# Will this change to a Trainium2 kernel pass its check?

The kernel runs 3 model parts in a row (ast, sdxl, stablelm) on the 8 cores of one Trainium2 chip. It is written with Tile and Bass and kept as a source tree under src/, which a build step joins into one file. The check builds it, runs it in the instruction-level simulator with the race detector on, and compares the outputs with a reference. The source before the change passes.

## The change

~~~diff
--- a/src/ast/attention.py
+++ b/src/ast/attention.py
@@ -10,7 +10,7 @@
     share(k, p, Norm(EPS, g, b, NORM_BANKS, GROUPS, grouped=GROUP), x, filler, buffer=p.hTq)
     p.ones = zero_row(k, p.Q) if i else 0
     k.warm(1, k.arena.banks[5])
-    kqv(k, p, Split(f"ast{i}", HEADS, CHUNKS, BANKS, START, q_on_act=True, bias=lambda b: cols.by_layer("b_kq", i, b), warm=1), hooks)
+    kqv(k, p, Split(f"ast{i}", HEADS, CHUNKS, BANKS, START, q_on_act=True, bias=lambda b: cols.by_layer("b_kq", i, b), warm=(2, 1)[i]), hooks)
 def out(k, p, i, filler, meanwhile=None):
     nc = k.nc
     k.loaded(f"b_o{i}", nc.vector)
--- a/src/ast/config.py
+++ b/src/ast/config.py
@@ -10,5 +10,5 @@
 EPS = 1e-5
 HEADS = Heads(3)
 BANKS = ((0, 1, 2), (4, 5, 6), (0, 1, 3))
-START = ("v", "v", "q", "own", "v", "v", "v", "far", "v", "row")
+START = ("q", "own", "v", "v", "v", "far", "v", "row")
 
--- a/src/ast/layer.py
+++ b/src/ast/layer.py
@@ -6,7 +6,7 @@
 from src.common.dims import HEAD, OWN
 from src.common.norm import measure
 from src.sdxl import memory
-def run(k, p, warm, more_loads, stages, sdxl):
+def run(k, p, warm, constants, more_loads, stages, sdxl):
     nc = k.nc
     clear_qk(k, p.Q, p.K, p.V, slice(0, HEADS.units))
     loaded = k.loaded("x", nc.vector)
@@ -14,6 +14,7 @@
         measure(k, p.x_in[:, a : a + 384], *loaded)
     k.warm(8, k.arena.banks[5])
     def first_steps():
+        constants()
         ones_row(k, p.K, slice(0, HEADS.units))
         p.x_mark = k.dve, k.dve.tick(nc.vector.tensor_copy(p.x[:, :WIDTH], p.x_in[:]))
     def clear_rest():
--- a/src/common/attend.py
+++ b/src/common/attend.py
@@ -18,9 +18,7 @@
         if u == 0:
             k.stream.window(windows[1], (k.pe, k.pe.at + 8))
         if last:
-            n = ex.sent("past").at // 8
-            ex.send("past", lambda me, to: [(k.ident[:32, 0:1], k.token[:, n : n + 1])], distances=(DIE,))
-            p.got["past"] = ex.got("past")
+            p.got["past"] = ex.past()
     ready = [(k.pool, p.ones), *p.k_marks]
     for eng in (nc.scalar, nc.vector):
         for name in heads.arrivals():
--- a/src/common/exchange.py
+++ b/src/common/exchange.py
@@ -60,6 +60,11 @@
         self.sent(name).expect(counts.pop())
     def got(self, name):
         return self.arrived(name), self.arrived(name).expect(self.due.pop(name))
+    def past(self):
+        k, n = self.k, self.sent("past").at // ENGINES
+        k.dve.wait(self.nc.gpsimd, k.idle_mark)
+        self.send("past", lambda me, to: [(k.idle[:32, 0:1], k.token[:, n : n + 1])], distances=(DIE,))
+        return self.got("past")
     def drain(self, *names):
         for name, tally in self.departures.items():
             if not names or name in names:
--- a/src/common/qkv.py
+++ b/src/common/qkv.py
@@ -11,9 +11,10 @@
         self.k_blocks = (units + 1) // 2
 def kqv(k, p, s, hooks={}):
     units, ex, T, pool = s.heads.units, k.exchange, k.nc.tensor, k.nc.gpsimd
-    p.q_marks = {}
+    p.q_marks, p.flat_marks = {}, {}
     p.got.pop("v", None)
     banks = [k.arena.banks[i] for i in s.kq_banks]
+    p.rest = Rest(k, p, s, banks)
     flat_free = [(k.pe, k.pe.at), ex.left("sum")]
     for slots, got in GROUPS:
         if got in hooks:
@@ -22,7 +23,7 @@
             own(k, p, s, banks)
             spread(k, p, slots[0], [*flat_free, *((tally, mark) for _, tally, mark in p.h_ready)])
             continue
-        if got != "die_b":
+        if got == "pair_a":
             k.warm(s.warm, k.arena.banks[5])
         tally, mark = p.got[got]
         tally.wait(T, mark)
@@ -38,13 +39,14 @@
                 continue
             evacuate(k, p, s, b, banks[b], mark)
             if b == 0:
-                if "past" in p.got:
-                    tally, mark = p.got["past"]
-                    tally.wait(pool, mark)
                 send(k, p, "k0", far_plan(slice(0, 1), K=p.K), (k.dve,))
+        if got == "pair_a":
+            tally, mark = p.got["past"]
+            tally.wait(pool, mark)
+            for _ in range(2):
+                p.rest.step("v")
     p.k_marks = [(k.dve, k.dve.at), (k.act, k.act.at)]
     send(k, p, "k", far_plan(slice(1, units), K=p.K))
-    p.rest = Rest(k, p, s, banks)
 def send(k, p, name, plan, tallies=None):
     for tally in tallies or (k.dve, k.act):
         tally.wait(k.nc.gpsimd, tally.at)
@@ -64,7 +66,7 @@
     for tally, mark in [*ready, (k.pool, k.pool.at)]:
         tally.wait(k.nc.gpsimd, mark)
     k.pool.tick(k.nc.gpsimd.tensor_copy(p.h_flat[:, :, slot * OWN : (slot + 1) * OWN], p.hTq[:, slot]))
-    p.flat_mark = k.pool.at
+    p.flat_marks[slot] = k.pool.at
 def block(k, p, s, b, slots, bank):
     w = k.stream.use(f"{s.layer}_kq")
     a, z = slots[0], slots[-1] + 1
@@ -114,7 +116,7 @@
         units, bank, w = s.heads.units, k.arena.banks[s.v_banks[n]], k.stream.use(f"{s.layer}_v")
         out, middle = bank.ap[:, : units * HEAD], s.chunks // 2
         if half == 0:
-            k.pool.wait(nc.tensor, p.flat_mark)
+            k.pool.wait(nc.tensor, p.flat_marks[min(n + 1, DIE - 1)])
             bank.claim(nc.tensor)
         for c in range(middle * half, s.chunks if half else middle):
             h = p.h_flat[:, c, n * P : (n + 1) * P]
--- a/src/schedule.py
+++ b/src/schedule.py
@@ -32,20 +32,22 @@
         k.stream.window(9)
         a.early.load(nc.scalar)
         nc.scalar.preload_act_table(ACTF.Exp)
-        a.cols.load(nc.sync)
-        q.load_table(k)
+        a.cols.load(nc.scalar)
         k.start_warm()
         identity(k)
         k.norm.start(k)
-        memory.constants(k, s)
+        a.got["past"] = k.exchange.past()
         def warm(n=8):
             k.warm(n, k.arena.banks[2])
+        def constants():
+            q.load_table(k)
+            memory.constants(k, s)
         def more_loads():
             s.cols.load(nc.sync)
             q.cols.load(nc.sync)
             q.load_angles(k, nc.sync)
         stages = [lambda: s.cols.turn(k.arena.banks[6]), *lm_plan.constants(k, q, *k.arena.banks[6:8])]
-        ast.run(k, a, warm, more_loads, stages, s)
+        ast.run(k, a, warm, constants, more_loads, stages, s)
         sdxl.attention(k, s, a.y0, a.x_mark, lambda: ast.gather(k, a, y0_all))
         sdxl.rest(k, s, a.y0, lambda: lm.clear(k, q), lm.in_mlp(k, q), lambda: lm.early_biases(k, q))
         lm.norm(k, q)
--- a/src/sdxl/config.py
+++ b/src/sdxl/config.py
@@ -9,7 +9,7 @@
 Y0_BANKS = ((0, 2, False), (2, 3, True), (3, 4, False), (4, 6, True))
 EPS = 1e-5
 HEADS = Heads(5)
-BANKS = ((0, 1, 2, 3, 6), (5, 4, 6), (0, 1, 2))
-START, LATER = ("v", "v", "own", "q", "far", "v", "row", "v"), (("q",), ("v",), ("v",))
+BANKS = ((0, 1, 2, 3, 6), (4, 5, 4), (0, 1, 2))
+START, LATER = ("v", "v", "own", "q", "far", "v", "row", "v"), (("q",),)
 PIECES = tuple((str(i // 2), 320 * (i % 2), 320 * i, 320) for i in range(4))
 
~~~

## Review

The change moves v steps of Rest into kqv, moves the past signal into Exchange.past, and alters the V banks of sdxl from (5, 4, 6) to (4, 5, 4). What do the lines of src/common/qkv.py show of kqv's order and the past wait?

~~~text
$ cat -n src/common/qkv.py | sed -n '1,80p'
1	from src.common.dims import ACTF, ALU, DIE, HEAD, OWN, P, UNIT
2	from src.common.heads import far_plan
3	GROUPS = (((0,), None), ((1,), "pair_a"), ((2,), "die_a"), ((3,), "die_b"))
4	V_CHUNKS = 3
5	class Split:
6	    def __init__(self, layer, heads, chunks, banks, start, later=(), q_on_act=False, bias=None, warm=0):
7	        self.layer, self.heads, self.chunks, self.bias, self.warm, units = layer, heads, chunks, bias, warm, heads.units
8	        self.kq_banks, self.v_banks, self.half_banks = banks
9	        self.start, self.later, self.q_on_act = start, later, q_on_act
10	        self.contents = [("k", u) for u in range(units)] + [("q", u) for u in range(units)]
11	        self.k_blocks = (units + 1) // 2
12	def kqv(k, p, s, hooks={}):
13	    units, ex, T, pool = s.heads.units, k.exchange, k.nc.tensor, k.nc.gpsimd
14	    p.q_marks = {}
15	    p.got.pop("v", None)
16	    banks = [k.arena.banks[i] for i in s.kq_banks]
17	    flat_free = [(k.pe, k.pe.at), ex.left("sum")]
18	    for slots, got in GROUPS:
19	        if got in hooks:
20	            hooks[got]()
21	        if not got:
22	            own(k, p, s, banks)
23	            spread(k, p, slots[0], [*flat_free, *((tally, mark) for _, tally, mark in p.h_ready)])
24	            continue
25	        if got != "die_b":
26	            k.warm(s.warm, k.arena.banks[5])
27	        tally, mark = p.got[got]
28	        tally.wait(T, mark)
29	        spread(k, p, slots[0], [(tally, mark)])
30	        last = slots is GROUPS[-1][0]
31	        if last:
32	            for eng in (k.nc.vector, k.nc.scalar):
33	                for sent in map(ex.sent, ("k0", "k")):
34	                    sent.wait(eng, sent.at)
35	        for b in range(s.k_blocks):
36	            mark = block(k, p, s, b, slots, banks[b])
37	            if not last:
38	                continue
39	            evacuate(k, p, s, b, banks[b], mark)
40	            if b == 0:
41	                if "past" in p.got:
42	                    tally, mark = p.got["past"]
43	                    tally.wait(pool, mark)
44	                send(k, p, "k0", far_plan(slice(0, 1), K=p.K), (k.dve,))
45	    p.k_marks = [(k.dve, k.dve.at), (k.act, k.act.at)]
46	    send(k, p, "k", far_plan(slice(1, units), K=p.K))
47	    p.rest = Rest(k, p, s, banks)
48	def send(k, p, name, plan, tallies=None):
49	    for tally in tallies or (k.dve, k.act):
50	        tally.wait(k.nc.gpsimd, tally.at)
51	    k.exchange.send(name, plan, distances=(DIE,))
52	    p.got[name] = k.exchange.got(name)
53	def own(k, p, s, banks):
54	    T, last = k.nc.tensor, len(p.h_ready) - 1
55	    for n, (c, tally, mark) in enumerate(p.h_ready):
56	        tally.wait(T, mark)
57	        w = k.stream.use_chunk(f"{s.layer}_kq", c)
58	        for b, bank in enumerate(banks):
59	            if n == 0:
60	                bank.claim(T)
61	            ins = T.matmul(bank.ap[:, :OWN], lhsT=w[:, b * P : (b + 1) * P], rhs=p.hTq[:, 0, c, :], start=n == 0, stop=n == last)
62	    k.pe.tick(ins)
63	def spread(k, p, slot, ready):
64	    for tally, mark in [*ready, (k.pool, k.pool.at)]:
65	        tally.wait(k.nc.gpsimd, mark)
66	    k.pool.tick(k.nc.gpsimd.tensor_copy(p.h_flat[:, :, slot * OWN : (slot + 1) * OWN], p.hTq[:, slot]))
67	    p.flat_mark = k.pool.at
68	def block(k, p, s, b, slots, bank):
69	    w = k.stream.use(f"{s.layer}_kq")
70	    a, z = slots[0], slots[-1] + 1
71	    out = bank.ap[:, a * OWN : z * OWN].rearrange("p (s t) -> p s t", t=OWN)
72	    for c in range(s.chunks):
73	        ins = k.nc.tensor.matmul(out, lhsT=w[:, c, b * P : (b + 1) * P], rhs=p.hTq[:, a:z, c, :], start=c == 0, stop=c == s.chunks - 1)
74	    return k.pe.tick(ins)
75	def evacuate(k, p, s, b, bank, mark, engines=None):
76	    nc = k.nc
77	    for side, (eng, tally) in enumerate(engines or ((nc.vector, k.dve), (nc.scalar, k.act))):
78	        name, u = s.contents[2 * b + side]
79	        rows = slice(side * HEAD, (side + 1) * HEAD)
80	        k.pe.wait(eng, mark)
~~~

Those lines did show kqv's order: group pair_a is slot 1, then die_a and die_b; the past wait stood at line 43 before send k0. Rest itself starts after line 80. What do its steps, claims and waits look like?

~~~text
$ cat -n src/common/qkv.py | sed -n '80,159p'
80	        k.pe.wait(eng, mark)
81	        dst = p.K[0:HEAD, 0, u, :] if name == "k" else p.Q[0:HEAD, u * UNIT : (u + 1) * UNIT]
82	        src, bias = bank.ap[rows, :UNIT], s.bias(b)[rows] if s.bias else None
83	        if eng is nc.vector:
84	            tally.tick(nc.vector.tensor_copy(dst, src) if bias is None else nc.vector.tensor_scalar(dst, src, bias, None, ALU.add))
85	        else:
86	            tally.tick(nc.scalar.copy(dst, src) if bias is None else nc.scalar.activation(dst, src, ACTF.Identity, bias=bias))
87	        if name == "q":
88	            p.q_marks[u] = tally, tally.at
89	        bank.give(tally)
90	class Rest:
91	    def __init__(self, k, p, s, banks):
92	        self.k, self.p, self.s = k, p, s
93	        self.blocks = list(zip(range(s.k_blocks, s.heads.units), banks[s.k_blocks :]))
94	        self.halves = [(n, half) for n in range(V_CHUNKS) for half in range(2)]
95	        self.v_left = k.exchange.left("v")
96	        self.on_sent = None
97	    def step(self, name):
98	        if name == "q":
99	            self.queries()
100	        else:
101	            self.values()
102	        if not (self.blocks or self.halves):
103	            self.p.h_pair_read = (self.k.pe, self.k.pe.at)
104	    def queries(self):
105	        k, s = self.k, self.s
106	        b, bank = self.blocks.pop(0)
107	        mark = block(k, self.p, s, b, range(1, DIE), bank)
108	        evacuate(k, self.p, s, b, bank, mark, 2 * ((k.nc.scalar, k.act) if s.q_on_act else (k.nc.vector, k.dve),))
109	        if not self.blocks:
110	            k.stream.release(f"{s.layer}_kq", mark)
111	    def values(self):
112	        k, p, s, nc = self.k, self.p, self.s, self.k.nc
113	        n, half = self.halves.pop(0)
114	        units, bank, w = s.heads.units, k.arena.banks[s.v_banks[n]], k.stream.use(f"{s.layer}_v")
115	        out, middle = bank.ap[:, : units * HEAD], s.chunks // 2
116	        if half == 0:
117	            k.pool.wait(nc.tensor, p.flat_mark)
118	            bank.claim(nc.tensor)
119	        for c in range(middle * half, s.chunks if half else middle):
120	            h = p.h_flat[:, c, n * P : (n + 1) * P]
121	            ins = nc.tensor.matmul(out, lhsT=h, rhs=w[:, c, :], start=c == 0, stop=c == s.chunks - 1)
122	        if half == 0:
123	            return
124	        k.pe.wait(nc.scalar, k.pe.tick(ins))
125	        self.v_left[0].wait(nc.scalar, self.v_left[1])
126	        k.act.tick(nc.scalar.copy(p.V[:, 0, n, 0:units, 0:HEAD], out.rearrange("p (u e) -> p u e", u=units)))
127	        bank.give(k.act)
128	        k.act.wait(nc.gpsimd, k.act.at)
129	        k.exchange.send("v", far_plan(slice(0, units), V=p.V, chunk=n), distances=(DIE,))
130	        if not self.halves:
131	            k.stream.release(f"{s.layer}_v")
132	            p.v_marks = [(k.act, k.act.at)]
133	            p.got["v"] = k.exchange.got("v")
134	            self.on_sent()
~~~

What do the lines of src/common/exchange.py show of tallies, send, got and departures?

~~~text
$ cat -n src/common/exchange.py | sed -n '1,80p'
1	from concourse import bass
2	from src.common.chip import ARMS, ENGINES, FAR, NEAR, place_of, rank_of
3	from src.common.dims import CORES, DIE
4	from src.common.tally import Tally
5	PORTS = 32
6	class Exchange:
7	    def __init__(self, k):
8	        self.k, self.nc = k, k.nc
9	        self.arrivals, self.departures = {}, {}
10	        self.due = {}
11	    def arrived(self, name):
12	        if name not in self.arrivals:
13	            self.arrivals[name] = Tally(self.k.tc, f"arrived_{name}")
14	        return self.arrivals[name]
15	    def sent(self, name):
16	        if name not in self.departures:
17	            self.departures[name] = Tally(self.k.tc, f"sent_{name}")
18	        return self.departures[name]
19	    def left(self, name):
20	        return self.sent(name), self.sent(name).at
21	    def send(self, name, plan, distances=range(CORES), ends=None):
22	        ends = ends or (lambda d: name)
23	        near, far = [d for d in distances if d < DIE], [d for d in distances if d >= DIE]
24	        if far:
25	            groups = ((NEAR, near), (FAR, far))
26	        elif len(near) > 1:
27	            groups = ((NEAR, near[0::2]), (FAR, near[1::2]))
28	        else:
29	            groups = ((NEAR, near), (FAR, near))
30	        for d in distances:
31	            self.arrived(ends(d))
32	            self.due[ends(d)] = self.due.get(ends(d), 0) + ENGINES * sum(d in group for _, group in groups)
33	        counts, idle = set(), []
34	        for arm in self.nc.gpsimd.switch_core_id(n=ARMS):
35	            me = rank_of(arm)
36	            transfers = []
37	            for mask, group in groups:
38	                pieces = []
39	                for d in group:
40	                    moves = plan(me, me ^ d)
41	                    end = dict(write_sem=self.arrived(ends(d)).sem, **place_of(arm, me ^ d))
42	                    moves = [m for src, dst in moves for m in cut(src, dst)]
43	                    if near == [d]:
44	                        moves = split(moves)[groups.index((mask, group))]
45	                    elif mask == FAR:
46	                        moves = moves[len(moves) // 2 :] + moves[: len(moves) // 2]
47	                    pieces += [([src], [bass.Dst(dst, **end)]) for src, dst in moves]
48	                if pieces:
49	                    transfers.append(bass.RemoteDMATransfer(dma_engine_mask=mask, pieces=pieces))
50	            if transfers:
51	                self.nc.gpsimd.remote_dma_fused(transfers, local_sem=self.sent(name).sem)
52	                counts.add(ENGINES * len(transfers))
53	            else:
54	                idle.append(rank_of(arm))
55	        assert len(counts) == 1, (name, counts)
56	        if idle:
57	            for arm in self.nc.gpsimd.switch_core_id(n=ARMS):
58	                if rank_of(arm) in idle:
59	                    self.nc.gpsimd.sem_inc(self.sent(name).sem, max(counts))
60	        self.sent(name).expect(counts.pop())
61	    def got(self, name):
62	        return self.arrived(name), self.arrived(name).expect(self.due.pop(name))
63	    def drain(self, *names):
64	        for name, tally in self.departures.items():
65	            if not names or name in names:
66	                tally.wait(self.nc.gpsimd, tally.at)
67	def split(moves):
68	    pairs = len(moves) // 2 * 2
69	    out = [moves[0:pairs:2], moves[1:pairs:2]]
70	    for src, dst in moves[pairs:]:
71	        half = src.shape[0] // 2
72	        out[0].append((src[:half], dst[:half]))
73	        out[1].append((src[half:], dst[half:]))
74	    return out
75	def cut(src, dst):
76	    side = dst if "SB" in str(dst.space) else src
77	    first, n = side.start_partition(), side.shape[0]
78	    edges = [0] + [e for e in range(1, n) if (first + e) % PORTS == 0] + [n]
79	    return [(src[a:z], dst[a:z]) for a, z in zip(edges, edges[1:])]
~~~

Rest claims v_banks[n] only at half 0 and sends v after each chunk; Exchange.send has no wait of its own, and left is a snapshot at Rest creation. Hazards named: the v chunk read against h_flat slots, v bank sharing, v/k0 peer overwrite before past, the token index, the idle mark, START counts and h_pair_read. How does src/common/attend.py use past and rest?

~~~text
$ cat -n src/common/attend.py | sed -n '1,80p'
1	from src.common.dims import ACTF, ALU, AXIS, BF16, DIE, HEAD, P, SCALE, UNIT
2	from src.common.heads import mix_plan
3	from src.common.tally import Slot
4	def attend(k, p, heads, windows, after_v=None, gelu=True, v_bias=None):
5	    ex, nc = k.exchange, k.nc
6	    att = Attention(k, heads, p)
7	    k.stream.ahead = 3
8	    def v_sent():
9	        k.stream.window(windows[0], ex.left("v"))
10	        if after_v:
11	            after_v()
12	    def after_unit(u):
13	        ex.drain("k0", "k", "v")
14	        for tally in (k.act, k.dve):
15	            tally.wait(nc.gpsimd, tally.at)
16	        last = u == heads.units - 1
17	        ex.send(heads.arrival(u), mix_plan(heads, u, p.mixT, p.mix_in), distances=range(DIE))
18	        if u == 0:
19	            k.stream.window(windows[1], (k.pe, k.pe.at + 8))
20	        if last:
21	            n = ex.sent("past").at // 8
22	            ex.send("past", lambda me, to: [(k.ident[:32, 0:1], k.token[:, n : n + 1])], distances=(DIE,))
23	            p.got["past"] = ex.got("past")
24	    ready = [(k.pool, p.ones), *p.k_marks]
25	    for eng in (nc.scalar, nc.vector):
26	        for name in heads.arrivals():
27	            ex.sent(name).wait(eng, ex.sent(name).at)
28	    p.rest.on_sent = v_sent
29	    att.run(ready, p, after_unit, v_bias)
30	    for name in heads.arrivals():
31	        p.got[name] = ex.got(name)
32	    if gelu:
33	        nc.scalar.preload_act_table(ACTF.Gelu_apprx_tanh)
34	class Attention:
35	    def __init__(self, k, heads, p):
36	        self.k, self.h = k, heads
37	        self.Q, self.K, self.V, self.mixT, self.PT, self.mixn = p.Q, p.K, p.V, p.mixT, p.PT, p.mixn
38	        b = k.arena.banks
39	        self.s_banks, self.t_banks, self.a_bank, self.r_bank = b[0:4], b[4:6], b[6], b[7]
40	        self.turn_bank = Slot(self.r_bank.ap[:HEAD])
41	        self.turn_bank.credits = list(self.r_bank.credits)
42	        self.nm2, self.nmb, self.recs = p.maxima
43	        self.maxima, self.rows, self.row_read, self.t_marks, self.norm_marks = {}, {}, {}, {}, {}
44	        self.scored = self.exps = 0
45	    def run(self, ready, p, after_unit, v_bias):
46	        self.p, self.far_k, self.after_unit, self.v_bias = p, (p.got["k0"], p.got["k"]), after_unit, v_bias
47	        self.q_marks, rest = p.q_marks, p.rest
48	        last = self.last = self.h.units - 1
49	        steps = [(u, tb, half) for u in range(1, last + 1) for tb in range(3) for half in range(2)]
50	        later = list(rest.s.later)
51	        def meanwhile():
52	            if later:
53	                for name in later.pop(0):
54	                    rest.step(name)
55	        def scores(n=1):
56	            for step in steps[:n]:
57	                self.score(*step)
58	            del steps[:n]
59	        for name in rest.s.start:
60	            if name in ("own", "far"):
61	                for tally, mark in ready:
62	                    tally.wait(self.k.nc.tensor, mark)
63	                for tb in range(3):
64	                    self.half(tb, int(name == "far"))
65	            elif name == "row":
66	                self.row(0, 0)
67	            else:
68	                rest.step(name)
69	        scores(2)
70	        self.block(0, 0, 0)
71	        self.row(0, 1)
72	        self.block(0, 0, 1)
73	        meanwhile()
74	        scores(2)
75	        self.block(0, 1, 0)
76	        self.row(0, 2)
77	        self.block(0, 1, 1)
78	        meanwhile()
79	        scores(2)
80	        self.block(0, 2, 0)
~~~

What does src/schedule.py show around the changed lines?

~~~text
$ cat -n src/schedule.py | sed -n '1,75p'
1	from concourse import mybir
2	from src.ast import layer as ast
3	from src.ast import plan as ast_plan
4	from src.common.chip import rank_of
5	from src.common.consts import identity
6	from src.common.core import Core
7	from src.common.dims import ACTF, BF16, TOKENS
8	from src.common.norm import NormBuffers
9	from src.common.section import hand_over, section
10	from src.sdxl import layer as sdxl
11	from src.sdxl import memory
12	from src.sdxl import plan as sdxl_plan
13	from src.stablelm import layer as lm
14	from src.stablelm import plan as lm_plan
15	from src.stablelm.output import stores
16	def run(tc, ins, outs):
17	    nc = tc.nc
18	    k = Core(tc, ins, outs)
19	    k.norm = NormBuffers(k)
20	    y0_all = nc.dram_tensor("y0_all", [TOKENS, 768], BF16)
21	    y1_all = nc.dram_tensor("y1_all", [TOKENS, 1280], BF16)
22	    a = ast_plan.Plan(k)
23	    s = sdxl_plan.Plan(k, a)
24	    q = lm_plan.Plan(k, s)
25	    rows_out = stores(q, outs[2])
26	    def late():
27	        hand_over(k, y0_all, "y0", ranks=(0,))
28	        hand_over(k, y1_all, "y1", ranks=(0,))
29	    with section(k, "first", apart=(y0_all, y1_all), late=late):
30	        k.stream.add(stream_order(k, a, s, q))
31	        k.stream.ahead = 5
32	        k.stream.window(9)
33	        a.early.load(nc.scalar)
34	        nc.scalar.preload_act_table(ACTF.Exp)
35	        a.cols.load(nc.sync)
36	        q.load_table(k)
37	        k.start_warm()
38	        identity(k)
39	        k.norm.start(k)
40	        memory.constants(k, s)
41	        def warm(n=8):
42	            k.warm(n, k.arena.banks[2])
43	        def more_loads():
44	            s.cols.load(nc.sync)
45	            q.cols.load(nc.sync)
46	            q.load_angles(k, nc.sync)
47	        stages = [lambda: s.cols.turn(k.arena.banks[6]), *lm_plan.constants(k, q, *k.arena.banks[6:8])]
48	        ast.run(k, a, warm, more_loads, stages, s)
49	        sdxl.attention(k, s, a.y0, a.x_mark, lambda: ast.gather(k, a, y0_all))
50	        sdxl.rest(k, s, a.y0, lambda: lm.clear(k, q), lm.in_mlp(k, q), lambda: lm.early_biases(k, q))
51	        lm.norm(k, q)
52	        sdxl.gather(k, s, y1_all)
53	        lm.project(k, q)
54	    store(tc, outs[1][:, :], y1_all[:TOKENS, :])
55	    store(tc, outs[0][:, :], y0_all[:TOKENS, :])
56	    with section(k, "lm", apart=q.rows):
57	        lm.attend(k, q)
58	        for t, _, _ in rows_out:
59	            hand_over(k, q.rows[t], f"lm_y{t}", ranks=(0,), eng=nc.gpsimd if t == 1 else nc.scalar)
60	        k.exchange.drain()
61	    for t, rows, out in rows_out:
62	        store(tc, out, rows, nc.sync if t < 2 else nc.scalar)
63	    print("loads outside the windows:", k.stream.late)
64	def stream_order(k, a, s, q):
65	    return a.items(k, s.memory_items(k)) + sdxl_plan.weights(k) + lm_plan.weights(k)
66	def store(tc, out, src, queue=None):
67	    engines = [mybir.EngineType.SP] + [mybir.EngineType.Activation] * (queue is tc.nc.scalar)
68	    for arm in tc.SwitchCoreId(engines):
69	        if rank_of(arm) == 0:
70	            (queue or tc.nc.sync).dma_start(out=out, in_=src)
~~~

schedule.py shows Core, the plans, then loads, identity and norm.start before ast.run; the START counts give six v steps with the two added. The peer's V may be cleared after its early past. What does src/ast/layer.py order around clear_qk and ones?

~~~text
$ cat -n src/ast/layer.py | sed -n '1,75p'
1	from src.ast.attention import out, qkv
2	from src.ast.config import HEADS, LAYERS, OWN_BLOCKS, WIDTH
3	from src.ast.mlp import mlp
4	from src.common.attend import attend
5	from src.common.consts import clear_qk, ones_row
6	from src.common.dims import HEAD, OWN
7	from src.common.norm import measure
8	from src.sdxl import memory
9	def run(k, p, warm, more_loads, stages, sdxl):
10	    nc = k.nc
11	    clear_qk(k, p.Q, p.K, p.V, slice(0, HEADS.units))
12	    loaded = k.loaded("x", nc.vector)
13	    for a in (0, 384):
14	        measure(k, p.x_in[:, a : a + 384], *loaded)
15	    k.warm(8, k.arena.banks[5])
16	    def first_steps():
17	        ones_row(k, p.K, slice(0, HEADS.units))
18	        p.x_mark = k.dve, k.dve.tick(nc.vector.tensor_copy(p.x[:, :WIDTH], p.x_in[:]))
19	    def clear_rest():
20	        rest = slice(HEADS.units, 5)
21	        clear_qk(k, p.Q, p.K, p.V, rest)
22	        ones_row(k, p.K, rest)
23	    for i in range(LAYERS):
24	        x = p.x_in if i == 0 else p.x
25	        if i == 0:
26	            qkv(k, p, i, x, lambda: (warm(5), p.early.turn(k.arena.banks[0])), dict(pair_a=first_steps, die_a=lambda: p.cols.turn(k.arena.banks[7])))
27	        else:
28	            qkv(k, p, i, x, warm, dict(pair_a=lambda: memory.turn(k, sdxl)))
29	            tally, mark = k.exchange.left("die_b")
30	            tally.wait(nc.sync, mark)
31	            more_loads()
32	        v_bias = lambda u, i=i: p.cols.by_layer("b_v", i, u)[:HEAD]
33	        attend(k, p, HEADS, windows=(22, 0), v_bias=v_bias)
34	        if i == 0:
35	            out(k, p, i, lambda: k.warm(4, k.arena.banks[3]), lambda: k.warm(2, k.arena.banks[3]))
36	        else:
37	            out(k, p, i, lambda: memory.make(k, sdxl, stages[:3]))
38	        if i == 1:
39	            sdxl.load_wide(k, ("b_o",))
40	        if i == 0:
41	            mlp(k, p, i, False, warm, clear_rest)
42	        else:
43	            mlp(k, p, i, True, warm, between={OWN_BLOCKS - 1: lambda: [stage() for stage in stages[3:]]})
44	def gather(k, p, y0_all):
45	    tally, mark = p.x_mark
46	    tally.wait(k.nc.gpsimd, mark)
47	    k.exchange.send("y0", lambda me, to: [(p.y0[:, :], y0_all[me * OWN : (me + 1) * OWN, :])] if to == 0 else [])
48	    k.exchange.got("y0")
~~~

What does src/common/core.py show of warm, idle_mark and the tallies?

~~~text
$ cat -n src/common/core.py | sed -n '1,70p'
1	from src.common.arena import Arena
2	from src.common.dims import BF16, P
3	from src.common.exchange import Exchange
4	from src.common.stream import Stream
5	from src.common.tally import Tally
6	class Core:
7	    def __init__(self, tc, ins, outs):
8	        self.tc, self.nc, self.ins, self.outs = tc, tc.nc, ins, outs
9	        self.pe = Tally(tc, "pe_done")
10	        self.act = Tally(tc, "act_done")
11	        self.dve = Tally(tc, "dve_done")
12	        self.pool = Tally(tc, "pool_done")
13	        self.loads = {}
14	        self.arena = Arena(tc.nc)
15	        self.ident = self.arena.kept("ident", [P, P], BF16)
16	        self.idle = self.arena.kept("idle", [P, 512], BF16)
17	        self.token = self.arena.kept("token", [32, 4], BF16)
18	        self.stream = Stream(self)
19	        self.exchange = Exchange(self)
20	    def start_warm(self):
21	        self.dve.tick(self.nc.vector.memset(self.idle[:], 0.0))
22	        self.idle_mark = self.dve.at
23	    def warm(self, n, bank, cols=512):
24	        nc = self.nc
25	        if not n:
26	            return
27	        self.dve.wait(nc.tensor, self.idle_mark)
28	        bank.claim(nc.tensor)
29	        for _ in range(n):
30	            nc.tensor.matmul(bank.ap[:, :cols], lhsT=self.idle[:, :P], rhs=self.idle[:, :cols], start=True, stop=True)
31	    def side(self, name, out, in_, queue=None):
32	        if name not in self.loads:
33	            self.loads[name] = Tally(self.tc, f"load_{name}")
34	        self.loads[name].tick((queue or self.nc.sync).dma_start(out=out, in_=in_), 16)
35	    def loaded(self, name, *engines):
36	        tally = self.loads[name]
37	        for eng in engines:
38	            tally.wait(eng, tally.at)
39	        return tally, tally.at
~~~

ast/layer.py:11 calls clear_qk once, before the layer loop, and the pair_a hook of layer 0 calls ones_row. Which engines and tallies do the clears of src/common/consts.py use?

~~~text
$ cat -n src/common/consts.py | sed -n '1,75p'
1	from src.common.dims import ALU, BF16, F32, HEAD, P, UNIT
2	def identity(k):
3	    nc, ident = k.nc, k.ident
4	    m = k.pool.tick(nc.gpsimd.memset(ident[:], 1.0))
5	    k.pool.wait(nc.gpsimd, m)
6	    k.pool.tick(
7	        nc.gpsimd.affine_select(
8	            out=ident[:], in_=ident[:], pattern=[[1, P]], compare_op=ALU.is_equal, fill=0.0, base=0, channel_multiplier=-1
9	        )
10	    )
11	    k.ident_mark = k.pool.at
12	class Columns:
13	    def __init__(self, k, name, offset, parts, rows_at):
14	        self.k, self.name, self.parts, self.first = k, f"{name}_cols", parts, {}
15	        total, self.layer_cols = 0, {}
16	        for key, src in parts:
17	            n = max(row + s.shape[0] for row, _, s in src) if isinstance(src, list) else src.shape[-1] // P
18	            self.first[key] = total
19	            self.layer_cols[key] = n // 2
20	            total += n
21	        assert total <= P
22	        self.total = total
23	        self.rows = k.arena.put(f"{name}_rows", [P, P], BF16, rows_at)
24	        self.cols = k.arena.put(f"{name}_cols", [P, total], F32, offset)
25	    def load(self, queue, keys=None):
26	        for key, src in self.parts:
27	            at = self.first[key]
28	            if keys is not None and key not in keys:
29	                continue
30	            if isinstance(src, list):
31	                for row, col, s in src:
32	                    n, m = s.shape
33	                    self.k.side(self.name, self.rows[at + row : at + row + n, col : col + m], s, queue)
34	            else:
35	                n = src.shape[-1] // P
36	                self.k.side(self.name, self.rows[at : at + n, :], src.rearrange("(n p) -> n p", p=P), queue)
37	    def turn(self, bank):
38	        k, nc = self.k, self.k.nc
39	        k.loaded(self.name, nc.tensor)
40	        k.pool.wait(nc.tensor, k.ident_mark)
41	        bank.claim(nc.tensor)
42	        out = bank.ap.bitcast(BF16)[:, : self.total]
43	        m = k.pe.tick(nc.tensor.transpose(out, self.rows[: self.total, :], k.ident[: self.total, : self.total]))
44	        k.pe.wait(nc.vector, m)
45	        m = k.dve.tick(nc.vector.tensor_copy(self.cols[:], out))
46	        bank.give(k.dve)
47	        for eng in (nc.vector, nc.scalar):
48	            k.dve.wait(eng, m)
49	    def by_layer(self, key, layer, n):
50	        at = self.first[key] + 2 * n + layer
51	        return self.cols[:, at : at + 1]
52	    def get(self, key, start=0, n=1):
53	        key, layer = key if key not in self.first else (key, 0)
54	        at = self.first[key] + layer * self.layer_cols[key] + start
55	        return self.cols[:, at : at + n]
56	def clear_qk(k, Q, K, V, units):
57	    nc = k.nc
58	    k.dve.tick(nc.vector.memset(V[:, 0, :, units, HEAD:], 1.0))
59	    k.dve.tick(nc.vector.memset(Q[64:P, units.start * UNIT : units.stop * UNIT], 0.0))
60	    k.dve.tick(nc.vector.memset(K[64:P, :, units], 0.0))
61	def ones_row(k, K, units):
62	    k.dve.wait(k.nc.vector, k.dve.at)
63	    k.dve.tick(k.nc.vector.memset(K[64:65, :, units], 1.0))
64	def zero_row(k, Q):
65	    nc = k.nc
66	    k.pe.wait(nc.gpsimd, k.pe.at)
67	    k.pool.wait(nc.gpsimd, k.pool.at)
68	    return k.pool.tick(nc.gpsimd.memset(Q[64:65], 0.0))
~~~

Bytes of idle, ident and token decide who else may lie there. What does src/common/arena.py show of the placement and of who shares K, V and h_flat?

~~~text
$ cat -n src/common/arena.py | sed -n '1,80p'
1	from src.common.dims import BANK, BF16, F32, P
2	from src.common.tally import Slot
3	RING = 91 * 1024
4	KEPT = RING
5	KEPT_PLAN = dict(
6	    ident=(0, 256),
7	    cols=(256, 1024),
8	    wide=(1280, 9216),
9	    x=(10496, 5120),
10	    memT=(15616, 4096),
11	    b_down=(15616, 2560),
12	    xn=(20736, 2560),
13	    hT=(23296, 1920),
14	    mix_in=(25216, 1920),
15	    stats=(27136, 192),
16	    small=(27328, 64),
17	    nm2=(27392, 64),
18	    nmb=(27456, 64),
19	    recs=(27520, 64),
20	    onehot=(27584, 1024),
21	    nmc=(28608, 64),
22	    nmcT=(28672, 1152),
23	    kvc=(29824, 832),
24	    lm_tables=(30656, 512),
25	    lm_cos=(31168, 384),
26	    lm_sin=(31840, 384),
27	    lm_masks=(32512, 512),
28	    idle=(33024, 1024),
29	    lm_shift=(34048, 32),
30	    token=(34112, 64),
31	)
32	KEPT_BYTES = 34176
33	SHARED = KEPT + KEPT_BYTES
34	SHARED_PLAN = dict(
35	    Q=(0, 3840),
36	    K=(3840, 7680),
37	    V=(11520, 3968),
38	    PT0=(15488, 4608),
39	    PT1=(20096, 4608),
40	    mixT=(24704, 2304),
41	    mixn0=(27008, 384),
42	    mixn1=(27392, 384),
43	    ast_hT=(49920, 4608),
44	    h_flat=(39680, 7680),
45	    sdxl_hTq=(54528, 7680),
46	    scratch=(30336, 2304),
47	    KTc=(33280, 2560),
48	    Vs=(27776, 2560),
49	    Vc=(35840, 3840),
50	    mem=(57600, 4096),
51	    q2=(7680, 3840),
52	    PTc=(39680, 3840),
53	    mix_tok=(27904, 2560),
54	    hT_all=(49920, 7680),
55	    sdxl_part=(21760, 7680),
56	    ast_hid=(39680, 4608),
57	    ast_part=(44288, 1536),
58	    ast_sums=(62208, 1536),
59	    sums_in=(39680, 10240),
60	    hid=(57600, 7680),
61	    act0=(65280, 768),
62	    act1=(66048, 768),
63	    lm_hT=(0, 3840),
64	    lm_xres=(3840, 2048),
65	    lm_K=(5888, 3072),
66	    lm_V=(8960, 2112),
67	    lm_K_far=(11520, 3072),
68	    lm_V_far=(14592, 2112),
69	    lm_Q=(16704, 3072),
70	    lm_wv=(29440, 10240),
71	    lm_cos0=(39680, 384),
72	    lm_cos1=(40064, 384),
73	    lm_sin0=(40448, 384),
74	    lm_sin1=(40832, 384),
75	    lm_PT0=(42752, 1344),
76	    lm_PT1=(44096, 1344),
77	    lm_mixT=(45440, 1536),
78	    lm_y=(46976, 2048),
79	    lm_mix_all=(49920, 6144),
80	    lm_vT=(60672, 1536),
~~~

V clears touch half 0 only (consts.py:58). A V send in the first ast layer now leaves earlier than before. Which start-up tiles does src/ast/plan.py place over V or K?

~~~text
$ cat -n src/ast/plan.py | sed -n '1,80p'
1	from src.ast.config import CHUNKS, DOWN, HEADS, LAYERS, OWN_BLOCKS, UP, WIDTH
2	from src.common.heads import HeadRows, V_COLS
3	from src.common.arena import KEPT, KEPT_PLAN, SHARED, SHARED_PLAN
4	from src.common.consts import Columns
5	from src.common.dims import BF16, DIE, F32, HEAD, OWN, P, UNIT
6	from src.common.stream import Entry, Grouped, Side, rows
7	from src.common.tally import Slot
8	EARLY_KEYS = ("g_a", "b_a")
9	GROUP = 3
10	COLUMN_KEYS = ("g_m", "b_m", "b_up")
11	WIDE_KEYS = ("b_o", "b_down")
12	OWN_HEADS = HEADS.units * HEAD
13	class Early:
14	    def __init__(self, k):
15	        self.k, n = k, len(EARLY_KEYS) * LAYERS * CHUNKS // GROUP
16	        self.rows = k.arena.put("ast_early_rows", [n, GROUP * P], BF16, SHARED + SHARED_PLAN["PT0"][0])
17	        self.cols = k.arena.put("ast_early_cols", [P, GROUP, n], F32, KEPT + KEPT_PLAN["cols"][0])
18	    def load(self, queue):
19	        for i, key in enumerate(EARLY_KEYS):
20	            src = self.k.ins[f"ast_{key}"].rearrange("l (g x) -> (l g) x", x=GROUP * P)
21	            n = src.shape[0]
22	            self.k.side("early", self.rows[n * i : n * (i + 1), :], src, queue)
23	    def turn(self, bank):
24	        k, nc, n = self.k, self.k.nc, self.rows.shape[0]
25	        k.loaded("early", nc.tensor)
26	        k.pool.wait(nc.tensor, k.ident_mark)
27	        bank.claim(nc.tensor)
28	        out = bank.ap.bitcast(BF16)[:, : GROUP * n]
29	        for c in range(GROUP):
30	            ins = nc.tensor.transpose(out[:, c * n : (c + 1) * n], self.rows[:, c::GROUP], k.ident[:n, :n])
31	        k.pe.wait(nc.vector, k.pe.tick(ins))
32	        m = k.dve.tick(nc.vector.tensor_copy(self.cols[:].rearrange("p c n -> p (c n)"), out))
33	        bank.give(k.dve)
34	        for eng in (nc.vector, nc.scalar):
35	            k.dve.wait(eng, m)
36	    def get(self, key, layer, chunk):
37	        g, c = divmod(chunk, GROUP)
38	        n = CHUNKS // GROUP
39	        at = (EARLY_KEYS.index(key) * LAYERS + layer) * n + g
40	        return self.cols[:, c, at : at + 1]
41	def columns(k):
42	    parts = [(key, k.ins[f"ast_{key}"].rearrange("l n -> (l n)")) for key in COLUMN_KEYS]
43	    b_k, b_q, b_v = (k.ins[f"ast_b_{key}"] for key in "kqv")
44	    parts.append(("b_kq", [(0, 0, b_k[:, 0:P]), (2, 0, b_k[:, P:]), (2, HEAD, b_q[:, :HEAD]), (4, 0, b_q[:, HEAD:])]))
45	    parts.append(("b_v", [(0, 0, b_v[:, 0:P]), (2, 0, b_v[:, HEAD:]), (4, 0, b_v[:, P:]), (4, HEAD, b_v[:, :HEAD])]))
46	    return Columns(k, "ast", KEPT + KEPT_PLAN["cols"][0] + 96, parts, SHARED + SHARED_PLAN["scratch"][0] + 256)
47	def weights(k):
48	    out = []
49	    for i in range(LAYERS):
50	        of = lambda key: k.ins[f"ast_w_{key}"][i]
51	        out.append(Entry(f"ast{i}_kq", CHUNKS, Grouped(of("k"), GROUP), Grouped(of("q"), GROUP)))
52	        out.append(Entry(f"ast{i}_v", CHUNKS, Grouped(of("v"), GROUP)))
53	        out.append(Entry(f"ast{i}_o", CHUNKS, HeadRows(of("o"), HEADS)))
54	        out += [Entry(f"ast{i}_up{n}", UP, rows(of("up"), UP * n, UP)) for n in range(CHUNKS // UP)]
55	        out += [Entry(f"ast{i}_down{n}", DOWN, rows(of("down"), DOWN * n, DOWN)) for n in range(OWN_BLOCKS // DOWN)]
56	    return out
57	class Plan:
58	    def __init__(self, k):
59	        a = k.arena
60	        self.x_in = a.put("x_in", [OWN, WIDTH], BF16, SHARED + SHARED_PLAN["PT1"][0])
61	        self.x = a.kept("x", [OWN, WIDTH], F32, tag="ast_x")
62	        self.y0 = a.put("ast_y0", [OWN, WIDTH], BF16, KEPT + KEPT_PLAN["x"][0] + 3072)
63	        self.wide = a.kept("wide", [OWN, 2 * len(WIDE_KEYS), WIDTH], BF16, tag="ast_wide")
64	        self.hTq = self.hT_all = a.shared("ast_hT", [P, DIE, CHUNKS, OWN], BF16)
65	        self.h_flat = a.shared("h_flat", [P, CHUNKS, UNIT], BF16, tag="ast_h_flat")
66	        self.Q = a.shared("Q", [P, 5 * UNIT], BF16)
67	        self.K = a.shared("K", [P, 2, 5, UNIT], BF16)
68	        self.V = a.shared("V", [P, 2, 3, 5, V_COLS], BF16)
69	        self.mixT = a.shared("mixT", [P, 2 * UNIT], BF16, tag="ast_mixT")
70	        self.mix_in = a.kept("mix_in", [P, 10, OWN], BF16)
71	        self.maxima = (a.kept("nm2", [P, 2, 3, 2], F32), a.kept("nmb", [P, 2, 4], BF16), a.kept("recs", [P, 2, 4], F32))
72	        self.mixn = [Slot(a.shared(f"mixn{i}", [P, 3, HEAD], BF16)[:]) for i in range(2)]
73	        self.PT = [Slot(a.shared(f"PT{i}", [P, 6, UNIT], BF16)[:]) for i in range(2)]
74	        self.h_pair_read = None
75	        self.hid = a.shared("ast_hid", [P, OWN_BLOCKS, 2 * OWN], BF16)
76	        self.acts = None
77	        self.part = a.shared("ast_part", [P, CHUNKS, OWN], BF16)
78	        self.sums_in = a.shared("ast_sums", [P, CHUNKS, OWN], BF16)
79	        self.got = {}
80	        self.early, self.cols = Early(k), columns(k)
~~~

Cols rows lie in scratch, early rows in PT0, x_in in PT1, none in V. V chunk 2 of sdxl now has row(0,0) between its halves in bank 4. Which banks do row, block and v reads of src/common/attend.py take?

~~~text
$ cat -n src/common/attend.py | sed -n '159,238p'
159	            self.far_k[1][0].wait(nc.tensor, self.far_k[1][1])
160	        ins = nc.tensor.matmul(pair[half].ap[:, :UNIT], lhsT=q, rhs=self.K[:, half, u, :], start=True, stop=True)
161	        if half == 0:
162	            return
163	        k.pe.wait(nc.vector, k.pe.tick(ins))
164	        if u >= 2:
165	            k.pe.wait(nc.vector, self.row_read[u - 2])
166	        src = k.arena.psum[:, first : first + 2, :UNIT]
167	        self.maxima[u, tb] = k.dve.tick(nc.vector.tensor_reduce(self.nmb[:, u % 2, tb : tb + 1], src, axis=AXIS.XY, op=ALU.max, negate=True))
168	        for bank in pair:
169	            bank.give(k.dve)
170	    def row(self, u, block=None):
171	        k, nc = self.k, self.k.nc
172	        blocks = range(3) if block is None else (block,)
173	        k.dve.wait(nc.tensor, self.maxima[u, blocks[-1]])
174	        self.r_bank.claim(nc.tensor)
175	        out = self.r_bank.ap[HEAD : HEAD + 1]
176	        for tb in blocks:
177	            ins = nc.tensor.matmul(out[:, tb * P : (tb + 1) * P], lhsT=self.nmb[:, u % 2, tb : tb + 1], rhs=k.ident[:], start=True, stop=True)
178	        self.row_read[u] = k.pe.tick(ins)
179	        k.pe.wait(nc.scalar, k.pe.at)
180	        a, z = blocks[0] * P, (blocks[-1] + 1) * P
181	        m = k.act.tick(nc.scalar.copy(self.Q[HEAD : HEAD + 1, u * UNIT + a : u * UNIT + z], out[:, a:z]))
182	        for tb in blocks:
183	            self.rows[u, tb] = m
184	        self.r_bank.give(k.act)
185	    def keys(self, u, c):
186	        half, c = divmod(c, 3)
187	        return self.K[:, half, u, c * P : (c + 1) * P]
188	    def exp_bank(self):
189	        self.exps += 1
190	        bank = self.t_banks[self.exps % 2]
191	        bank.claim(self.k.nc.tensor)
192	        return bank
193	    def exp(self, step, ins, bank, src, dst):
194	        k, nc, u = self.k, self.k.nc, step[0]
195	        k.pe.wait(nc.scalar, k.pe.tick(ins))
196	        self.PT[u % 2].claim(nc.scalar)
197	        self.t_marks[step] = k.act.tick(nc.scalar.activation(dst, src, ACTF.Exp, scale=SCALE))
198	        bank.give(k.act)
199	    def chunk(self, u, c):
200	        k, nc = self.k, self.k.nc
201	        k.act.wait(nc.tensor, self.rows[u, 2])
202	        bank = self.exp_bank()
203	        ins = nc.tensor.matmul(bank.ap[:, :UNIT], lhsT=self.keys(u, c), rhs=self.Q[:, u * UNIT : (u + 1) * UNIT], start=True, stop=True)
204	        self.exp((u, c), ins, bank, bank.ap[:, :UNIT], self.PT[u % 2].ap[:, c, :])
205	    def block(self, u, tb, half):
206	        k, nc = self.k, self.k.nc
207	        k.act.wait(nc.tensor, self.rows[u, tb])
208	        bank, q = self.exp_bank(), self.query(u, tb)
209	        for c in range(3):
210	            ins = nc.tensor.matmul(bank.ap[:, c * P : (c + 1) * P], lhsT=self.keys(u, 3 * half + c), rhs=q, start=True, stop=True)
211	        src = bank.ap[:, :UNIT].rearrange("p (c n) -> p c n", c=3)
212	        self.exp((u, tb, half), ins, bank, src, self.PT[u % 2].ap[:, 3 * half : 3 * half + 3, tb * P : (tb + 1) * P])
213	    def wait_values(self, far):
214	        for tally, mark in self.p.v_marks:
215	            tally.wait(self.k.nc.tensor, mark)
216	        if far:
217	            tally, mark = self.p.got["v"]
218	            tally.wait(self.k.nc.tensor, mark)
219	    def sum(self, u, tb, c, out, start, stop):
220	        lhsT, v = self.PT[u % 2].ap[:, c, tb * P : (tb + 1) * P], self.V[:, c // 3, c % 3, u, : HEAD + 1]
221	        return self.k.nc.tensor.matmul(out, lhsT=lhsT, rhs=v, start=start, stop=stop, skip_group_check=True)
222	    def values(self, u, c):
223	        k, n = self.k, HEAD + 1
224	        if c == 0:
225	            self.a_bank.claim(k.nc.tensor)
226	        k.act.wait(k.nc.tensor, self.t_marks[u, c])
227	        for tb in range(3):
228	            ins = self.sum(u, tb, c, self.a_bank.ap[:, tb * n : (tb + 1) * n], (c, tb) == (0, 0), c == 5)
229	        if c == 5:
230	            self.summed(u, ins)
231	    def block_values(self, u, tb, bank):
232	        k, n = self.k, HEAD + 1
233	        col = tb * n if u == 0 else 0
234	        if u or tb == 0:
235	            bank.claim(k.nc.tensor)
236	        for half in range(2):
237	            self.wait_values(half == 1)
238	            k.act.wait(k.nc.tensor, self.t_marks[u, tb, half])
~~~

The banks 4 and 5 are claimed by exp_bank after the start list. The v claims of bank 4 in kqv follow the norm of share closely. Which banks does src/common/norm.py claim, give back and read until when?

~~~text
$ cat -n src/common/norm.py | sed -n '1,80p'
1	from src.common.dims import ACTF, ALU, BF16, F32, OWN, P
2	class NormBuffers:
3	    def __init__(self, k):
4	        a = k.arena
5	        self.stats = a.kept("stats", [OWN, 8, 6], F32)
6	        self.small = a.kept("small", [OWN, 8], F32)
7	        self.xn = a.kept("xn", [OWN, 1280], BF16)
8	        self.hT = a.kept("hT", [P, 10, OWN], BF16)
9	        self.xn_free = []
10	        self.hT_free = []
11	        self.measured = 0
12	        self.placed = []
13	    def start(self, k):
14	        k.pool.tick(k.nc.gpsimd.memset(self.small[:, 7:8], -0.5))
15	def measure(k, src, tally, mark):
16	    b = k.norm
17	    tally.wait(k.nc.vector, mark)
18	    k.dve.tick(k.nc.vector.bn_stats(b.stats[:, b.measured, :], src))
19	    b.measured += 1
20	def statistics(k, eps, again=0):
21	    nc, b = k.nc, k.norm
22	    V, n = nc.vector, b.measured
23	    k.dve.wait(V, k.dve.at)
24	    if again:
25	        k.dve.wait(V, k.dve.tick(V.tensor_copy(b.stats[:, n : n + again, :], b.stats[:, :again, :])))
26	    mean, var, rs = b.small[:, 0:1], b.small[:, 1:2], b.small[:, 2:3]
27	    m = k.dve.tick(V.bn_aggr(b.small[:, 0:2], b.stats[:, : n + again, :].rearrange("p a b -> p (a b)")))
28	    k.dve.wait(V, m)
29	    k.dve.wait(nc.gpsimd, k.dve.tick(V.tensor_scalar(rs, var, eps, None, ALU.add)))
30	    k.pool.wait(nc.gpsimd, k.pool.at)
31	    k.pool.wait(V, k.pool.tick(nc.gpsimd.tensor_tensor(rs, rs, b.small[:, 7:8], op=ALU.pow)))
32	    b.measured = 0
33	    return mean, rs
34	def layer_norm(k, x, eps, groups, gain, shift, targets=None, out=None, cols=None, again=0, filler=None, grouped=1):
35	    nc, b = k.nc, k.norm
36	    out = b.hT if out is None else out
37	    cols = cols or slice(0, OWN)
38	    targets = targets or (lambda block: [block])
39	    mean, rs = statistics(k, eps, again)
40	    for tally, mark in b.xn_free:
41	        tally.wait(nc.vector, mark)
42	    blocks = groups[-1][1]
43	    half = (blocks + 1) // 2
44	    marks = []
45	    for a, z in ((0, half), (half, blocks)):
46	        part = slice(a * P, z * P)
47	        for at, tally, mark in b.placed:
48	            if at < z * P:
49	                tally.wait(nc.vector, mark)
50	        marks.append(k.dve.tick(nc.vector.tensor_scalar(b.xn[:, part], x[:, part], mean, rs, ALU.subtract, ALU.mult)))
51	    b.placed = []
52	    if filler:
53	        filler()
54	    turned = []
55	    banks = [k.arena.banks[i] for i in (6, 7, 4, 3)]
56	    for (a, z, _), bank in zip(groups, banks):
57	        bank.claim(nc.tensor)
58	        k.dve.wait(nc.tensor, marks[0 if z <= half else 1])
59	        for c in range(a, z):
60	            dst = bank.ap.bitcast(BF16)[:, (c - a) * OWN : (c - a + 1) * OWN]
61	            first = c // grouped * grouped * P
62	            t = nc.tensor.transpose(dst, b.xn[:, first + c % grouped : first + grouped * P : grouped], k.ident[:OWN, :OWN])
63	        turned.append(k.pe.tick(t))
64	    b.xn_free = [(k.pe, k.pe.at)]
65	    ready = []
66	    for n, ((a, z, on_act), bank, mark) in enumerate(zip(groups, banks, turned)):
67	        eng, tally = (nc.scalar, k.act) if on_act else (nc.vector, k.dve)
68	        k.pe.wait(eng, mark)
69	        for t2, m2 in b.hT_free:
70	            t2.wait(eng, m2)
71	        if gain is None:
72	            src = bank.ap.bitcast(BF16)[:, : (z - a) * OWN].rearrange("p (c n) -> p c n", n=OWN)[:, :, cols]
73	            dst = out[:, a:z, :]
74	            tally.tick(nc.scalar.copy(dst, src) if on_act else nc.vector.tensor_copy(dst, src))
75	            ready += [(n, c, tally, tally.at) for c in range(a, z)]
76	            bank.give(tally)
77	            continue
78	        for c in range(a, z):
79	            src = bank.ap.bitcast(BF16)[:, (c - a) * OWN : (c - a + 1) * OWN][:, cols]
80	            for to in targets(c):
~~~

Norm gives no open read of bank 4 past own. Is the changed kernel free of the hazards named?

## Verdict

1. The change runs V chunk 0 in pair_a, sends it early, adds a start-up past, and moves constants and load_table into the first pair_a hook.
2. One mark after all slots guarded h_flat. Now chunk n waits for slot min(n+1, 3): tokens 0-127, 128-255 and 256-383 over slots of 96 end in slots 1, 2 and 3. Later spreads write other columns.
3. The peer's V half was guarded by past before k0 (qkv.py:41-43). Now past is awaited before the first V send. At start-up, clears touch V half 0 (consts.py:58); early rows, x_in and cols rows lie in PT0, PT1 and scratch.
4. Past goes out four times, matching the four token columns. The next past needs K and V sent after the previous wait. Its idle source is waited for.
5. Sent v is drained in after_unit (attend.py:13) before the next layer.
6. Banks: own waits for the norm's evacuations before V claims bank 4. In sdxl chunk 2 spans row(0,0), which uses bank 7; exp_bank claims 4 or 5 afterwards. Six V and two q steps remain.
7. The biggest risk, the early cross-die V write, comes out ordered.

Forecast: passes.

## The check

~~~text
tile_stack_ast_sdxl_stablelm.py: 37 modules, 2713 lines
Relative error of output 0 in the simulator: 3.935e-03
Relative error of output 1 in the simulator: 4.765e-03
Relative error of output 2 in the simulator: 5.059e-03
1 passed
~~~

## What the pass rests on

The run passed with three small errors, so no hazard fired. A new choice is the h_flat mark of each V chunk. Does the kernel fail when the mark is one slot too early?

In Rest.values of src/common/qkv.py the wait of the tensor engine on flat_marks[min(n + 1, DIE - 1)] orders the gpsimd copies into h_flat ahead of the V matmuls. Chunk 0 reads tokens 0 to 127, so 32 tokens of slot 1, which starts at 96. With flat_marks[n] chunk 0 waits for slot 0 only, and in the pair_a group the copy of slot 1 has only just been issued. The matmuls and that copy then have no order, and the race detector should report a RaceCondition on h_flat.

~~~diff
--- a/src/common/qkv.py
+++ b/src/common/qkv.py
@@ -116,7 +116,7 @@
         units, bank, w = s.heads.units, k.arena.banks[s.v_banks[n]], k.stream.use(f"{s.layer}_v")
         out, middle = bank.ap[:, : units * HEAD], s.chunks // 2
         if half == 0:
-            k.pool.wait(nc.tensor, p.flat_marks[min(n + 1, DIE - 1)])
+            k.pool.wait(nc.tensor, p.flat_marks[n])
             bank.claim(nc.tensor)
         for c in range(middle * half, s.chunks if half else middle):
             h = p.h_flat[:, c, n * P : (n + 1) * P]
~~~

Data race: likely a RaceCondition between the gpsimd tensor_copy into ast_h_flat (qkv.py spread) and the tensor matmul of V chunk 0 in the first ast layer; an uninitialized read of h_flat is the less likely form.

~~~text
tile_stack_ast_sdxl_stablelm.py: 37 modules, 2713 lines
E   concourse.bass_interp.WorkerRaceCondition: Worker process crashed during simulation: 8 (exit code 1)
E   Worker 8 raised bass_rust.RaceCondition: Single-core race (core 7)
E   READ(timed_kernel/ast_h_flat_107) without proper synchronization with prior op WRITE(timed_kernel/ast_h_flat_107) which is Pool instruction #16, but this READ is only synchronized with Pool instructions through #11.
E   Prior Instruction I-1453 :  PL TensorCopy wait:S[pool_done]>=8 out=[dt.bfloat16@timed_kernel/ast_h_flat_107_set+96:[[2304, 128], [384, 6], [1, 96]]] in=[dt.bfloat16@timed_kernel/ast_hT_106_set+576:[[2304, 128], [1, 576]]]  update:S[pool_done]++1 layer=timed_kernel
E   Current Instruction I-1470 :  PE Matmult wait:S[pool_done]>=5 out=[dt.float32@psum_set+2048:[[4096, 128], [1, 192]]] in=[dt.bfloat16@timed_kernel/ring_94_set+2304:[[46592, 128], [1, 192]], dt.bfloat16@timed_kernel/ast_h_flat_107_set:[[2304, 128], [1, 128]]] start_tensor_calc=True stop_tensor_calc=False tile_size=(128, 128) tile_position=(0, 0)  layer=timed_kernel
E   Prior WRITE AP: PhysicalAccessPattern(ap=[[2304, 128], [384, 6], [1, 96]], offset=96, dtype=dt.bfloat16, dynamic_ap_info=None, memref='timed_kernel/ast_h_flat_107', memsetref='timed_kernel/ast_h_flat_107_set', shape_register=None, bass_ap=None)
E   Current READ AP: PhysicalAccessPattern(ap=[[2304, 128], [1, 128]], offset=0, dtype=dt.bfloat16, dynamic_ap_info=None, memref='timed_kernel/ast_h_flat_107', memsetref='timed_kernel/ast_h_flat_107_set', shape_register=None, bass_ap=None)
E   Shadow view of prior WRITE:139
E   Shadow view of current READ:141
E   Prior Instruction Traceback:
E     File "test_sim_stack_ast_sdxl_stablelm.py", line 1161, in test_tile_stack_ast_sdxl_stablelm
E       _rtest()
E     File "test_sim_stack_ast_sdxl_stablelm.py", line 867, in test_tile_stack_ast_sdxl_stablelm
E       _ret = tile_stack_ast_sdxl_stablelm_kernel(tc, ins, outs)
E     File "src/main.py:36, in tile_stack_ast_sdxl_stablelm_kernel
E       schedule__run(tc, ins, outs)
E     File "src/schedule.py:50, in schedule__run
E       ast_layer__run(k, a, warm, constants, more_loads, stages, s)
E     File "src/ast/layer.py:27, in ast_layer__run
E       ast_attention__qkv(k, p, i, x, lambda: (warm(5), p.early.turn(k.arena.banks[0])), dict(pair_a=first_steps, die_a=lambda: p.cols.turn(k.arena.banks[7])))
E     File "src/ast/attention.py:13, in ast_attention__qkv
E       common_qkv__kqv(k, p, common_qkv__Split(f"ast{i}", ast_config__HEADS, ast_config__CHUNKS, ast_config__BANKS, ast_config__START, q_on_act=True, bias=lambda b: cols.by_layer("b_kq", i, b), warm=(2, 1)[i]), hooks)
E     File "src/common/qkv.py:30, in common_qkv__kqv
E       common_qkv__spread(k, p, slots[0], [(tally, mark)])
E     File "src/common/qkv.py:68, in common_qkv__spread
E       k.pool.tick(k.nc.gpsimd.tensor_copy(p.h_flat[:, :, slot * common_dims__OWN : (slot + 1) * common_dims__OWN], p.hTq[:, slot]))
E   Current Instruction Traceback:
E     File "test_sim_stack_ast_sdxl_stablelm.py", line 1161, in test_tile_stack_ast_sdxl_stablelm
E       _rtest()
E     File "test_sim_stack_ast_sdxl_stablelm.py", line 867, in test_tile_stack_ast_sdxl_stablelm
E       _ret = tile_stack_ast_sdxl_stablelm_kernel(tc, ins, outs)
E     File "src/main.py:36, in tile_stack_ast_sdxl_stablelm_kernel
E       schedule__run(tc, ins, outs)
E     File "src/schedule.py:50, in schedule__run
E       ast_layer__run(k, a, warm, constants, more_loads, stages, s)
E     File "src/ast/layer.py:27, in ast_layer__run
E       ast_attention__qkv(k, p, i, x, lambda: (warm(5), p.early.turn(k.arena.banks[0])), dict(pair_a=first_steps, die_a=lambda: p.cols.turn(k.arena.banks[7])))
E     File "src/ast/attention.py:13, in ast_attention__qkv
E       common_qkv__kqv(k, p, common_qkv__Split(f"ast{i}", ast_config__HEADS, ast_config__CHUNKS, ast_config__BANKS, ast_config__START, q_on_act=True, bias=lambda b: cols.by_layer("b_kq", i, b), warm=(2, 1)[i]), hooks)
E     File "src/common/qkv.py:47, in common_qkv__kqv
...
E       self.values()
E     File "src/common/qkv.py:123, in values
E       ins = nc.tensor.matmul(out, lhsT=h, rhs=w[:, c, :], start=c == 0, stop=c == s.chunks - 1)
E   caused by RuntimeError: in instruction I-1470: OpDebugInfo(OpDebugInfoData { op_name: None, tensorizer_id: None, filename: Some("tile_stack_ast_sdxl_stablelm.py"), lineno: Some(1183), bass_funcname: Some("common_qkv__Rest.values"), kernel_name: Some("test_tile_stack_ast_sdxl_stablelm:timed_kernel"), 
1 failed
~~~

## Why

The changed kernel passes with V chunk 0 computed in the pair_a group. In src/common/qkv.py each spread stores its pool_done count in p.flat_marks by slot, and Rest.values makes the tensor engine wait for slot min(n + 1, DIE - 1) before chunk n reads h_flat. With flat_marks[n], the check raised a RaceCondition on worker 8: a PE Matmult reading columns 0 to 127 of ast_h_flat waited for pool_done 5, which did not cover the Pool TensorCopy writing from column 96 on. That run tests this mark alone; the past waits and the bank changes were not isolated. In these runs the V matmuls held when their wait covered the copies of all h_flat slots they read, and chunk 0 raced when its wait stopped one slot short.

Read before the verdict: src/common/qkv.py:1-80, src/common/qkv.py:80-159, src/common/exchange.py:1-80, src/common/attend.py:1-80, src/schedule.py:1-75, src/ast/layer.py:1-75, src/common/core.py:1-70, src/common/consts.py:1-75, src/common/arena.py:1-80, src/ast/plan.py:1-80, src/common/attend.py:159-238, src/common/norm.py:1-80.
